# Will this change to a Trainium2 kernel pass its check?

The kernel runs 3 model parts in a row (lintf, moonenc, read2) on the 8 cores of one Trainium2 chip. It is written with Tile and Bass and kept as a source tree under src/, which a build step joins into one file. The check builds it, runs it in the instruction-level simulator with the race detector on, and compares the outputs with a reference. The source before the change passes.

## The change

~~~diff
--- a/src/common/stream.py
+++ b/src/common/stream.py
@@ -1,9 +1,18 @@
 from src.common.core import whole
 RING = 16
+VECTORS = 5
 class Stream:
     def __init__(self, k):
         self.k = k
         self.ring = [k.tc.alloc_semaphore(f"load{r}") for r in range(RING)]
+        self.own = [k.tc.alloc_semaphore(f"vector{r}") for r in range(VECTORS)]
+    def vectors(self, name, loads):
+        k, done = self.k, {}
+        with k.tc.tile_critical(name=name, done=done):
+            for n, (tensor, dst, src) in enumerate(loads):
+                k.nc.gpsimd.dma_start(out=dst, in_=src).then_inc(self.own[n], 16)
+                done[(self.own[n], 16)] = [tensor]
+            whole(done)
     def run(self, name, first, loads, pace=0, queues=1):
         k, done = self.k, {}
         with k.tc.tile_critical(name=name, done=done):
--- /dev/null
+++ b/src/common/warm.py
@@ -0,0 +1,14 @@
+from src.common.core import whole
+def inline(k, bank, count):
+    ident = k.const.ident
+    wide = ident[:].rearrange("p (o n) -> p o n", o=1).to_broadcast([128, 4, 128])
+    for _ in range(count):
+        put = k.nc.tensor.matmul(k.banks[bank][:].rearrange("p (o n) -> p o n", o=4), ident[:], wide, start=True, stop=True)
+    return put
+def run(k, bank, count):
+    done = {}
+    with k.tc.tile_critical(name="warm", done=done):
+        inline(k, bank, count).then_inc(k.e0, 1)
+        done[(k.e0, 1)] = [k.const.ident, k.banks[bank]]
+        whole(done)
+
--- a/src/lintf/attend.py
+++ b/src/lintf/attend.py
@@ -38,8 +38,8 @@
 def scalar(k, t):
     for i in range(6):
         norm1.evacuate(k, t, i)
-        if i in (2, 3):
-            for n in (0, 1) if i == 2 else (2, 3):
+        if i in (1, 2):
+            for n in (0, 1) if i == 1 else (2, 3):
                 fold.weights(k, t, n)
     qkv.scalar(k, t)
     for n in range(6, 12):
@@ -49,7 +49,7 @@
 def vector(k, t):
     for i in range(7):
         norm1.stats(k, t, i)
-        if i == 4:
+        if i == 5:
             for n in range(4, 8):
                 fold.weights(k, t, n)
             fold.biases(k, t)
--- a/src/lintf/finish.py
+++ b/src/lintf/finish.py
@@ -1,23 +1,28 @@
 from src.common.core import Alu, whole
 from src.lintf.config import OWN
-def run(k, t, x):
-    nc, done, c, b = k.nc, {}, k.const, k.banks
+def half(k, t, c, done):
+    nc, cols = k.nc, slice(512 * c, 512 * c + 512)
+    out = k.banks[c][:OWN, :]
+    nc.tensor.matmul(out, k.const.ones[:1, :OWN], k.const.b_mdown[:, cols], start=True, stop=False)
+    for r in range(8):
+        put = nc.tensor.matmul(out, k.const.ident[:OWN, :OWN], t.part[:, r, cols], start=False, stop=r == 7)
+    put.then_inc(k.mm, 1)
+    nc.vector.wait_ge(k.mm, 1)
+    nc.vector.tensor_tensor(t.y0[c][:], out, t.res[:, cols], op=Alu.add).then_inc(k.mm_d, 1)
+    done[(k.mm, 1)] = [t.part, k.const.ones, k.const.b_mdown, k.const.ident, k.banks[c]]
+    done[(k.mm_d, 1)] = [t.y0[c], t.res, k.banks[c]]
+def first(k, t, x):
+    done = {}
     with k.tc.tile_critical(name="lintf_finish", done=done):
-        for half in range(2):
-            cols = slice(512 * half, 512 * half + 512)
-            out = b[half][:OWN, :]
-            nc.tensor.matmul(out, c.ones[:1, :OWN], c.b_mdown[:, cols], start=True, stop=False)
-            for r in range(8):
-                put = nc.tensor.matmul(out, c.ident[:OWN, :OWN], t.part[:, r, cols], start=False, stop=r == 7)
-            put.then_inc(k.mm, 1)
-            if half == 0:
-                nc.tensor.nop().then_inc(k.pace, 1)
-            nc.vector.wait_ge(k.mm, half + 1)
-            nc.vector.tensor_tensor(t.y0[:, cols], out, t.res[:, cols], op=Alu.add).then_inc(k.mm_d, 1)
-        nc.vector.drain()
-        nc.vector.tensor_copy(x[:], t.y0[:, :416]).then_inc(k.e0, 1)
-        done[(k.mm, 2)] = [t.part, c.ones, c.b_mdown, c.ident, b[0], b[1]]
-        done[(k.mm_d, 2)] = [t.y0, t.res, b[0], b[1]]
-        done[(k.e0, 1)] = [t.y0, x]
+        half(k, t, 0, done)
+        k.nc.tensor.nop().then_inc(k.pace, 1)
+        k.nc.vector.drain()
+        k.nc.vector.tensor_copy(x[:], t.y0[0][:, :416]).then_inc(k.e0, 1)
+        done[(k.e0, 1)] = [t.y0[0], x]
+        whole(done)
+def second(k, t):
+    done = {}
+    with k.tc.tile_critical(name="lintf_rest", done=done):
+        half(k, t, 1, done)
         whole(done)
 
--- a/src/lintf/layer.py
+++ b/src/lintf/layer.py
@@ -21,13 +21,17 @@
             gain += exchange.scatter(cc, 0, t.part[16 * i:16 * i + 16], t.yp[i][:], "R (S a) n -> S a R n")
         exchange.arrived(cc, 0, gain, t.part)
 def finish(k, t, x):
-    last.run(k, t, x)
+    last.first(k, t, x)
+def rest(k, t):
+    last.second(k, t)
 def give(k, t):
-    every = k.nc.dram_tensor("y0_rows", [8, 96, 1024], BF)
+    every = k.nc.dram_tensor("y0_rows", [8, 96, 2, 512], BF)
     with exchange.open_(k, 1, every) as cc:
-        gain = exchange.gather(cc, 0, every[:], t.y0[:], "R p n -> S R p n")
+        gain = 0
+        for c in range(2):
+            gain += exchange.gather(cc, 0, every[:, :, c, :], t.y0[c][:], "R p n -> S R p n")
         exchange.arrived(cc, 0, gain, every)
-    return every
+    return every.rearrange("r p c n -> r p (c n)")
 def store(k, every, out):
     exchange.store_rows(k, every, out)
 
--- a/src/lintf/outproj.py
+++ b/src/lintf/outproj.py
@@ -1,4 +1,4 @@
-from src.common import constants, flips, norms
+from src.common import constants, flips, norms, warm
 from src.common.core import Alu, whole
 from src.lintf.config import EPS, KT, OWN
 FLIP_BANKS = (2, 3)
@@ -47,13 +47,14 @@
         multiply(k, t)
         residual(k, t)
         normalize(k, t)
+        warm.inline(k, 4, 10)
         flip(k, t)
         keep(k, t)
         norms.finish(k, done, 1, t.res)
         done[(k.mm, 2)] = [t.mixA, t.w_o, c.ones, c.b_o, b[0], b[1]]
         done[(k.mm_d, 2)] = [t.xr, t.res, b[0], b[1]]
         done[(k.e0, 1)] = [t.res, t.h2, k.norm.root, k.norm.shift]
-        done[(k.flip, 2)] = [t.h2, c.ident, b[2], b[3]]
+        done[(k.flip, 2)] = [t.h2, c.ident, b[2], b[3], b[4]]
         done[(k.flip_a, 1)] = [t.h2T[0], c.late_f, b[2]]
         done[(k.flip_d, 1)] = [t.h2T[1], c.late_f, b[3]]
         whole(done)
--- a/src/lintf/plan.py
+++ b/src/lintf/plan.py
@@ -24,13 +24,14 @@
         ("mix", "live", 13856, (128, 6, 128), BF),
         ("mixT", "live", 15392, (128, 8, 6, 16), BF),
         ("mixA", "live", 16928, (128, 8, 96), BF),
-        ("res", "live", 18464, (96, 1024), F32),
-        *((f"h2T{c}", "live", 22560 + 768 * c, (128, 4, 96), BF) for c in range(2)),
-        ("xr", "live", 24096, (96, 1024), BF),
-        ("h2", "live", 26144, (96, 1024), BF),
-        ("y0", "flip", 16384, (96, 1024), BF),
+        ("res", "live", 20128, (96, 1024), F32),
+        *((f"h2T{c}", "live", 24224 + 768 * c, (128, 4, 96), BF) for c in range(2)),
+        ("xr", "live", 25760, (96, 1024), BF),
+        ("h2", "live", 27808, (96, 1024), BF),
+        *((f"y0_{c}", "flip", 16384 + 1024 * c, (96, 512), BF) for c in range(2)),
     ])
     t.x = [getattr(t, f"x{i}") for i in range(6)]
+    t.y0 = [t.y0_0, t.y0_1]
     t.h2A, t.h2T = [t.h2A0, t.h2A1], [t.h2T0, t.h2T1]
     t.yp = [getattr(t, f"yp{i}") for i in range(6)]
     return t
--- a/src/moonenc/attend.py
+++ b/src/moonenc/attend.py
@@ -47,7 +47,7 @@
         outproj.run(k, t, l)
         mlp.run(k, t, l)
         norms.finish(k, done, 1, t.x)
-        done[(k.flip, 4)] = [t.h, t.mix, c.ident, b[5], b[7]]
+        done[(k.flip, 4)] = [t.h, t.mix, c.ident, b[5], b[6], b[7]]
         done[(k.flip_a, 2)] = [t.mT, t.hT, c.late_f, b[7]]
         done[(k.flip_d, 2)] = [t.mT, t.hT, c.late_f, b[5]]
         done[(k.mm, 1)] = [t.mT, weight(t, "w_o", l)]
--- a/src/moonenc/enter.py
+++ b/src/moonenc/enter.py
@@ -1,7 +1,7 @@
 from src.common import flips, norms
 from src.common.core import Alu, whole
 from src.moonenc import norm
-from src.moonenc.config import HEAD, HEADS, KP, KT, OWN, TURN, WIDTH
+from src.moonenc.config import AUG, HEAD, HEADS, KP, KT, OWN, PAD, TURN, WIDTH
 from src.moonenc.plan import weight
 ORDER = "kvq"
 FLIP_BANKS = (3, 4)
@@ -32,16 +32,29 @@
     hd = (t.hd_k, t.hd_q)[n]
     k.nc.tensor.wait_ge(k.top, n + 1)
     k.nc.tensor.wait_ge(k.exp, n + 1)
+    if n:
+        k.nc.tensor.wait_ge(k.e0, 1)
     blocks = [hd[:, 2 * p:2 * p + 2, :].rearrange("p h e -> p (h e)") for p in range(4)]
     flips.flip(k, FLIP_BANKS[n], blocks, OWN).then_inc(k.flip, 1)
-def keep(k, t, n):
-    src = k.half(FLIP_BANKS[n])[:, :4 * OWN].rearrange("p (k t) -> p k t", k=4)
-    k.nc.scalar.wait_ge(k.flip, 3 + n)
-    flips.copy_out(k.nc.scalar, (t.kT, t.qT)[n][:], src).then_inc(k.flip_a, 1)
+def keep_keys(k, t):
+    src = k.half(FLIP_BANKS[0])[:, :4 * OWN].rearrange("p (k t) -> p k t", k=4)
+    k.nc.scalar.wait_ge(k.flip, 3)
+    flips.copy_out(k.nc.scalar, t.kT[:], src).then_inc(k.flip_a, 1)
+def keep_queries(k, t):
+    for u, (engine, event) in enumerate(((k.nc.scalar, k.flip_a), (k.nc.vector, k.flip_d))):
+        rows = slice(PAD * u, PAD * u + PAD)
+        src = k.half(FLIP_BANKS[1])[rows, :4 * OWN].rearrange("p (k t) -> p k t", k=4)
+        engine.wait_ge(k.flip, 4)
+        flips.copy_out(engine, t.qT[rows, u::2, :], src).then_inc(event, 1)
+def clear(k, t):
+    k.nc.gpsimd.memset(t.hd_q[:, :, HEAD:AUG], 0.0).then_inc(k.e0, 1)
+    k.nc.gpsimd.wait_ge(k.mm, 3)
+    k.nc.gpsimd.memset(t.qM[:], 0.0).then_inc(k.e1, 1)
 def run(k, t, l):
     nc, done, c, b = k.nc, {}, k.const, k.banks
     with k.tc.tile_critical(name=f"moon_enter{l}", done=done):
         norm.run(k, t, "moonenc_g_a", l, 0, 0, 0)
+        clear(k, t)
         norm.ready(k, 0, 0)
         for n in range(3):
             project(k, t, l, n)
@@ -50,17 +63,20 @@
         flip(k, t, 0)
         nc.scalar.wait_ge(k.mm, 2)
         nc.scalar.copy(t.v[:, :, :HEAD], b[1][:OWN, :WIDTH].rearrange("p (h e) -> p h e", h=HEADS)).then_inc(k.val_a, 1)
-        keep(k, t, 0)
+        keep_keys(k, t)
         turn(k, t, 1)
         rest(k, t, 1)
         flip(k, t, 1)
-        keep(k, t, 1)
+        keep_queries(k, t)
         norms.finish(k, done, 1, t.x)
-        done[(k.flip, 4)] = [t.h, t.hd_k, t.hd_q, c.ident, b[3], b[4], b[5], b[7]]
+        done[(k.flip, 4)] = [t.h, t.hd_k, t.hd_q, c.ident, b[3], b[4], b[5], b[6], b[7]]
         done[(k.flip_a, 1)] = [b[7]]
         done[(k.flip_a, 2)] = [t.kT, b[3]]
         done[(k.flip_a, 3)] = [t.hT, c.late_f, t.qT, b[4]]
-        done[(k.flip_d, 1)] = [t.hT, c.late_f, b[5]]
+        done[(k.flip_d, 1)] = [b[5]]
+        done[(k.flip_d, 2)] = [t.hT, c.late_f, t.qT, b[4]]
+        done[(k.e0, 1)] = [t.hd_q]
+        done[(k.e1, 1)] = [t.qM]
         done[(k.mm, 3)] = [t.hT, *(weight(t, "w_" + n, l) for n in "qkv"), b[0], b[1], b[2]]
         done[(k.low, 2)] = [t.tab, b[0], b[2]]
         done[(k.top, 2)] = [t.turn, t.hd_k, t.hd_q]
--- a/src/moonenc/norm.py
+++ b/src/moonenc/norm.py
@@ -1,5 +1,6 @@
-from src.common import constants, flips, norms
+from src.common import constants, flips, norms, warm
 from src.moonenc.config import EPS, KP, KT, OWN
+WARM = 8
 BANKS = (7, 5)
 def run(k, t, gain, l, flipped, left_a, left_d):
     nc = k.nc
@@ -7,6 +8,7 @@
     norms.stats(k, 0, t.x[:], OWN, EPS)
     norms.shift(k, 0, OWN)
     norms.scale(k, 0, t.h[:], t.x[:], OWN)
+    warm.inline(k, 6, WARM)
     nc.tensor.wait_ge(k.scaled, 1)
     for g in range(2):
         nc.tensor.wait_ge((k.flip_a, k.flip_d)[g], (left_a, left_d)[g])
--- a/src/moonenc/plan.py
+++ b/src/moonenc/plan.py
@@ -21,11 +21,11 @@
         ("mx", "live", 13280, (96, 8, 2), F32),
         ("inv", "live", 13344, (96, 8), F32),
         ("kT", "live", 13376, (128, 4, 96), BF),
-        ("qT", "live", 14144, (128, 4, 96), BF),
-        ("qM", "live", 14912, (128, 4, 96), BF),
+        ("qT", "live", 14144, (128, 8, 96), BF),
         ("v", "live", 15680, (96, 8, 53), BF),
         ("h", "live", 16544, (96, 416), BF),
-        ("hT", "live", 17376, (128, 4, 96), BF),
+        ("hT", "live", 17696, (128, 4, 96), BF),
+        ("qM", "live", 16544, (128, 8, 96), BF),
         ("x", "live", 18464, (96, 416), F32),
         ("mix", "live", 26272, (96, 416), BF),
         ("mT", "live", 27104, (KP, 4, 96), BF),
--- a/src/moonenc/prepare.py
+++ b/src/moonenc/prepare.py
@@ -8,13 +8,14 @@
                 put = nc.gpsimd.tensor_copy(t.tab[:, j, :, e], t.raw[:, j, :])
         put.then_inc(k.e0, 1)
         nc.gpsimd.memset(t.hd_q[:], 0.0)
+        nc.gpsimd.memset(t.qT[:], 0.0)
         nc.gpsimd.memset(t.hd_k[:], 0.0)
-        nc.gpsimd.memset(t.v[:], 1.0)
-        nc.gpsimd.memset(t.hT[96:, 3, :], 1.0).then_inc(k.e1, 1)
+        nc.gpsimd.memset(t.v[:], 1.0).then_inc(k.e1, 1)
         nc.gpsimd.wait_ge(k.e1, 1)
+        nc.gpsimd.memset(t.hT[96:, 3, :], 1.0)
         nc.gpsimd.memset(t.hd_k[:, :, HEAD:HEAD + 1], 1.0).then_inc(k.e1, 1)
         done[(k.e0, 1)] = [t.tab, t.raw]
-        done[(k.e1, 2)] = [t.hd_q, t.hd_k, t.v, t.hT]
+        done[(k.e1, 2)] = [t.hd_q, t.qT, t.hd_k, t.v, t.hT]
         whole(done)
 assert KP >= 96
 
--- a/src/moonenc/scores.py
+++ b/src/moonenc/scores.py
@@ -3,11 +3,10 @@
 from src.moonenc.config import HEAD, OWN, PAD
 def multiply(k, t, n):
     p, u, half = n // 4, n % 2, n // 2 % 2
-    rows = slice(PAD * u, PAD * u + HEAD)
     if n >= 3:
         k.nc.tensor.wait_ge(k.score_d, n - 2)
     out = k.banks[n % 3][:OWN, :384].rearrange("p (r t) -> p r t", r=4)
-    k.nc.tensor.matmul(out, t.qT[rows, p, :], t.kA[rows, 4 * half:4 * half + 4, p, :], start=True, stop=True).then_inc(k.score, 1)
+    k.nc.tensor.matmul(out, t.qT[:, 2 * p + u, :], t.kA[:, 4 * half:4 * half + 4, p, :], start=True, stop=True).then_inc(k.score, 1)
     if n == 8:
         k.nc.tensor.nop().then_inc(k.pace, 1)
 def maximum(k, t, n):
@@ -25,5 +24,8 @@
     flips.flip(k, 7, [t.hd_q[:, 2 * p:2 * p + 2, :].rearrange("p h e -> p (h e)")], OWN).then_inc(k.flip, 1)
 def keep(k, t, p):
     k.nc.scalar.wait_ge(k.flip, p + 1)
-    flips.copy_out(k.nc.scalar, t.qM[:, p, :], k.half(7)[:, :OWN]).then_inc(k.flip_a, 1)
+    for u in range(2):
+        rows = slice(PAD * u, PAD * u + PAD)
+        put = flips.copy_out(k.nc.scalar, t.qM[rows, 2 * p + u, :], k.half(7)[rows, :OWN])
+    put.then_inc(k.flip_a, 1)
 
--- a/src/moonenc/weigh.py
+++ b/src/moonenc/weigh.py
@@ -1,18 +1,17 @@
 from src.common.core import Act, Alu
-from src.moonenc.config import AUG, HEAD, HEADS, OWN, PAD, SCALE
+from src.moonenc.config import AUG, HEAD, HEADS, OWN, SCALE
 def order(k, t, p):
     src = t.kA[:, :, p, :].rearrange("p r (i a) -> p i r a", i=6)
     k.nc.gpsimd.tensor_copy(t.kB[:, p].rearrange("p i (r a) -> p i r a", r=8), src).then_inc(k.e0, 1)
 def multiply(k, t, n):
     p, u, half = n // 4, n % 2, n // 2 % 2
-    rows = slice(PAD * u, PAD * u + AUG)
     k.nc.tensor.wait_ge(k.flip_a, p + 1)
     k.nc.tensor.wait_ge(k.e0, p + 1)
     if n >= 3:
         k.nc.tensor.wait_ge(k.exp, n - 2)
     for j in range(3):
         i = 3 * half + j
-        put = k.nc.tensor.matmul(k.banks[3 + n % 3][:, OWN * j:OWN * j + OWN], t.kB[rows, p, i, :], t.qM[rows, p, :],
+        put = k.nc.tensor.matmul(k.banks[3 + n % 3][:, OWN * j:OWN * j + OWN], t.kB[:, p, i, :], t.qM[:, 2 * p + u, :],
                                  start=True, stop=True)
     put.then_inc(k.mm, 1)
 def exp(k, t, n):
--- a/src/schedule.py
+++ b/src/schedule.py
@@ -1,4 +1,4 @@
-from src.common import constants, core, norms, stream
+from src.common import constants, core, norms, stream, warm
 from src.lintf import layer as lintf
 from src.lintf import plan as lintf_plan
 from src.moonenc import layer as moonenc
@@ -17,8 +17,8 @@
 def program(k, lt, mt, rt, ins, outs):
     weights = stream.Stream(k)
     tables = read2_plan.table_loads(rt, ins)
-    first = lintf_plan.first_loads(lt, ins) + constants.early_loads(k.const, ins)
-    n = weights.run("load_first", 0, first, queues=2)
+    weights.vectors("load_vectors", constants.early_loads(k.const, ins))
+    n = weights.run("load_first", 0, lintf_plan.first_loads(lt, ins), queues=2)
     pid = k.nc.sync.partition_id()
     norms.prepare(k)
     constants.prepare(k)
@@ -26,34 +26,39 @@
     small = lintf_plan.own_loads(lt, ins, pid) + constants.late_loads(k.const, ins) + moonenc_plan.angle_loads(mt, ins, pid)
     n = weights.run("load_small", n, small)
     lintf.attend_and_share(k, lt)
+    warm.run(k, 3, 14)
     constants.turn_late(k)
     lintf.project_and_share(k, lt)
+    warm.run(k, 4, 20)
     n = weights.run("load_moon0", n, moonenc_plan.mlp_loads(mt, ins, 0), pace=1)
     n = weights.run("load_table2", n, tables[2:4], pace=2)
     lintf.expand_and_share(k, lt)
     table.run(k, rt, 2)
+    moonenc_prepare.run(k, mt)
     lintf.finish(k, lt, mt.x)
     n = weights.run("load_table4", n, tables[4:], pace=3)
-    moonenc_prepare.run(k, mt)
     moonenc.enter_and_share(k, mt, 0)
+    lintf.rest(k, lt)
     table.run(k, rt, 3)
+    table.run(k, rt, 4)
     moonenc.attend(k, mt, 0)
     every = lintf.give(k, lt)
     moonenc.tail(k, mt, 0)
     n = weights.run("load_moon1", n, moonenc_plan.mlp_loads(mt, ins, 1) + tables[:2] + moonenc_plan.qkvo_loads(mt, ins, 1), pace=4)
     moonenc.enter_and_share(k, mt, 1)
-    table.run(k, rt, 4)
+    table.run(k, rt, 5)
+    table.run(k, rt, 0)
     moonenc.attend(k, mt, 1)
     moonenc.tail(k, mt, 1)
     n = weights.run("load_read", n, read2_plan.mlp_loads(rt, ins), pace=5)
     lintf.store(k, every, outs[0])
     moonenc.round_rows(k, mt)
     read2.enter_and_share(k, rt, mt.y1)
-    table.run(k, rt, 5)
+    table.run(k, rt, 1)
     read2.gate_and_share(k, rt)
-    table.run(k, rt, 0)
+    warm.run(k, 4, 8)
     read2.norm_and_share(k, rt)
-    table.run(k, rt, 1)
+    warm.run(k, 4, 12)
     every = moonenc.give(k, mt)
     read2.read_and_share(k, rt)
     moonenc.store(k, every, outs[1])
~~~

## Review

The first question is which files make up src/, so that the placement of memory, the semaphores and the schedule can be located.

~~~text
$ wc -l src/*
    1 src/NAME
  206 src/build.py
   33 src/common/arena.py
   86 src/common/constants.py
   30 src/common/core.py
   13 src/common/exchange.py
   17 src/common/flips.py
   48 src/common/norms.py
   20 src/common/stream.py
   82 src/lintf/attend.py
    8 src/lintf/config.py
   22 src/lintf/finish.py
   25 src/lintf/fold.py
   32 src/lintf/layer.py
   42 src/lintf/mix.py
   56 src/lintf/mlp.py
   19 src/lintf/norm1.py
   59 src/lintf/outproj.py
   51 src/lintf/plan.py
   53 src/lintf/qkv.py
   36 src/lintf/scores.py
   13 src/main.py
   57 src/moonenc/attend.py
    9 src/moonenc/config.py
   69 src/moonenc/enter.py
   27 src/moonenc/layer.py
   35 src/moonenc/mlp.py
   23 src/moonenc/norm.py
   22 src/moonenc/outproj.py
   57 src/moonenc/plan.py
   19 src/moonenc/prepare.py
   28 src/moonenc/scores.py
   37 src/moonenc/weigh.py
   10 src/read2/config.py
   36 src/read2/enter.py
   41 src/read2/gate.py
   27 src/read2/layer.py
   36 src/read2/merge.py
   36 src/read2/outnorm.py
   55 src/read2/plan.py
  122 src/read2/readout.py
   33 src/read2/table.py
   60 src/schedule.py
 1791 total
~~~

The listing shows 43 files; the three plan.py files and src/common/arena.py are likely places for the placement of memory. The question now is which byte ranges and groups src/moonenc/plan.py gives to hT, qM, h, x and its neighbours.

~~~text
$ cat -n src/moonenc/plan.py | sed -n '1,57p'
1	import concourse.bass as bass
2	from src.common.core import BF, F32
3	from src.moonenc.config import KP
4	def place(k):
5	    rows = [(f"w_{n}{l}", "moon", 3328 * j, (KP, 4, 416), BF) for j, n in enumerate("qkvo") for l in range(2)]
6	    for l in range(2):
7	        at = 13312 + 24960 * l
8	        rows += [
9	            (f"w_up{l}", "moon", at, (KP + 1, 4, 1664), BF),
10	            (f"w_dn{l}", "moon", at + 13312, (128, 13, 416), BF),
11	            (f"b_dn{l}", "moon", at + 24128, (1, 416), BF),
12	        ]
13	    return k.arena.place_all("moon", rows + [
14	        ("kA", "live", 0, (128, 8, 4, 96), BF),
15	        ("vA", "live", 6144, (128, 6, 8, 53), BF),
16	        ("hd_k", "live", 11232, (96, 8, 64), BF),
17	        ("hd_q", "live", 12256, (96, 8, 64), BF),
18	        ("turn", "live", 20128, (96, 4, 8, 16, 2), F32),
19	        ("kB", "live", 20128, (128, 4, 6, 128), BF),
20	        ("gT", "live", 20128, (128, 13, 96), BF),
21	        ("mx", "live", 13280, (96, 8, 2), F32),
22	        ("inv", "live", 13344, (96, 8), F32),
23	        ("kT", "live", 13376, (128, 4, 96), BF),
24	        ("qT", "live", 14144, (128, 4, 96), BF),
25	        ("qM", "live", 14912, (128, 4, 96), BF),
26	        ("v", "live", 15680, (96, 8, 53), BF),
27	        ("h", "live", 16544, (96, 416), BF),
28	        ("hT", "live", 17376, (128, 4, 96), BF),
29	        ("x", "live", 18464, (96, 416), F32),
30	        ("mix", "live", 26272, (96, 416), BF),
31	        ("mT", "live", 27104, (KP, 4, 96), BF),
32	        ("pT", "live", 27872, (128, 4, 3, 96), BF),
33	        ("tab", "live", 30528, (96, 2, 16, 2), F32),
34	        ("raw", "live", 30784, (96, 2, 16), BF),
35	        ("y1", "live", 16544, (96, 416), BF),
36	    ])
37	def weight(t, name, l):
38	    return getattr(t, f"{name}{l}")
39	def loads(t, ins, l):
40	    return qkvo_loads(t, ins, l) + mlp_loads(t, ins, l)
41	def qkvo_loads(t, ins, l):
42	    out = []
43	    for n in "kvqo":
44	        w = weight(t, f"w_{n}", l)
45	        out.append((w, w[:], ins[f"moonenc_w_{n}"][l].rearrange("(p k) n -> p k n", p=KP)))
46	    return out
47	def mlp_loads(t, ins, l):
48	    up, dn, bd = (weight(t, n, l) for n in ("w_up", "w_dn", "b_dn"))
49	    return [
50	        (up, up[:KP], ins["moonenc_w_up"][l].rearrange("(p k) n -> p k n", p=KP)),
51	        (up, up[KP:, 3, :], ins["moonenc_b_up"][l].rearrange("(o n) -> o n", o=1)),
52	        (dn, dn[:], ins["moonenc_w_down"][l].rearrange("(k p) n -> p k n", p=128)),
53	        (bd, bd[:], ins["moonenc_b_down"][l].rearrange("(o n) -> o n", o=1)),
54	    ]
55	def angle_loads(t, ins, pid):
56	    return [(t.raw, t.raw[16 * i:16 * i + 16, j, :], ins[n][bass.ds(pid * 16 + 128 * i, 16), :])
57	            for j, n in enumerate(("moonenc_cos", "moonenc_sin")) for i in range(6)]
~~~

The listing named src/common/arena.py with 33 lines. The question is how a group name and an offset become an SBUF address, and what the arena itself verifies about overlaps between tiles.

~~~text
$ cat -n src/common/arena.py | sed -n '1,33p'
1	from concourse import mybir
2	BF, F32 = mybir.dt.bfloat16, mybir.dt.float32
3	SIZE = {BF: 2, F32: 4}
4	REGIONS = {
5	    "const": (0, 6400),
6	    "moon": (6400, 64512),
7	    "table": (70912, 55296),
8	    "flip": (126208, 55296),
9	    "live": (181504, 31328),
10	}
11	TOTAL = 212832
12	BANKS = 8
13	class Arena:
14	    def __init__(self, nc):
15	        self.nc, self.base, self.placed = nc, -(-nc.sbuf_base // 32) * 32, {}
16	        self.slab = nc.sbuf_tensor("slab", [128, TOTAL // 4], F32)
17	        self.slab.__enter__()
18	    def close(self):
19	        self.slab.__exit__(None, None, None)
20	    def place(self, name, region, at, shape, dtype):
21	        first, size = REGIONS[region]
22	        need = SIZE[dtype]
23	        for n in shape[1:]:
24	            need *= n
25	        assert at % 32 == 0 and at + need <= size, f"{name}: {at} + {need} bytes in {region} ({size})"
26	        assert name not in self.placed, name
27	        self.placed[name] = self.nc.alloc_sbuf_tensor_at(name, list(shape), dtype, offset=self.base + first + at)
28	        return self.placed[name]
29	    def place_all(self, prefix, rows):
30	        out = type(prefix, (), {})()
31	        for name, region, at, shape, dtype in rows:
32	            setattr(out, name, self.place(f"{prefix}_{name}", region, at, shape, dtype))
33	        return out
~~~

The arena places every tile with alloc_sbuf_tensor_at, so overlaps are left to the caller. The listing named src/lintf/plan.py with 51 lines. The question is which tiles lie near the moved res, h2T, xr and h2 and near the split y0 tiles.

~~~text
$ cat -n src/lintf/plan.py | sed -n '1,51p'
1	import concourse.bass as bass
2	from src.common.core import BF, F32
3	def place(k):
4	    t = k.arena.place_all("lintf", [
5	        *((f"x{i}", "table", 2048 * i, (128, 1024), BF) for i in range(6)),
6	        ("hT", "table", 12288, (128, 8, 768), BF),
7	        ("w_qkv", "table", 24576, (128, 3, 8, 128), BF),
8	        ("h", "table", 30720, (128, 3, 1024), BF),
9	        ("elu", "table", 36864, (128, 4, 384), F32),
10	        ("w_g", "table", 43008, (128, 3, 8, 128), BF),
11	        ("row", "table", 49152, (1, 1, 128), F32),
12	        ("rows", "table", 49664, (1, 2, 128), BF),
13	        ("w_o", "flip", 0, (128, 8, 1024), BF),
14	        ("w_up", "flip", 16384, (128, 8, 512), BF),
15	        ("w_dn", "flip", 24576, (128, 4, 1024), BF),
16	        *((f"h2A{c}", "flip", 32768 + 6144 * c, (128, 8, 4, 96), BF) for c in range(2)),
17	        ("hidT", "flip", 45056, (128, 4, 6, 128), BF),
18	        ("qT", "flip", 51200, (128, 768), BF),
19	        ("kT", "flip", 52736, (128, 768), BF),
20	        ("part", "flip", 0, (96, 8, 1024), BF),
21	        ("sT", "live", 0, (128, 2, 2688), BF),
22	        *((f"yp{i}", "live", 2048 * i, (128, 1024), BF) for i in range(6)),
23	        ("va", "live", 12288, (128, 6, 2, 65), BF),
24	        ("mix", "live", 13856, (128, 6, 128), BF),
25	        ("mixT", "live", 15392, (128, 8, 6, 16), BF),
26	        ("mixA", "live", 16928, (128, 8, 96), BF),
27	        ("res", "live", 18464, (96, 1024), F32),
28	        *((f"h2T{c}", "live", 22560 + 768 * c, (128, 4, 96), BF) for c in range(2)),
29	        ("xr", "live", 24096, (96, 1024), BF),
30	        ("h2", "live", 26144, (96, 1024), BF),
31	        ("y0", "flip", 16384, (96, 1024), BF),
32	    ])
33	    t.x = [getattr(t, f"x{i}") for i in range(6)]
34	    t.h2A, t.h2T = [t.h2A0, t.h2A1], [t.h2T0, t.h2T1]
35	    t.yp = [getattr(t, f"yp{i}") for i in range(6)]
36	    return t
37	def first_loads(t, ins):
38	    x = ins["lintf_x"]
39	    loads = [(t.x[i], t.x[i][:], x[128 * i:128 * i + 128, :]) for i in range(6)]
40	    for j, n in enumerate(("w_q", "w_k", "w_v")):
41	        loads.append((t.w_qkv, t.w_qkv[:, j], ins["lintf_" + n].rearrange("(p k) n -> p k n", p=128)))
42	    return loads
43	def later_loads(t, ins):
44	    loads = []
45	    for w, n, order, parts in ((t.w_o, "w_o", "(k p)", 4), (t.w_up, "w_mup", "(p k)", 2), (t.w_dn, "w_mdown", "(k p)", 2)):
46	        src = ins["lintf_" + n].rearrange(f"{order} n -> p k n", p=128)
47	        step = src.shape[1] // parts
48	        loads += [(w, w[:, c * step:(c + 1) * step, :], src[:, c * step:(c + 1) * step, :]) for c in range(parts)]
49	    return loads
50	def own_loads(t, ins, pid):
51	    return [(t.xr, t.xr[16 * i:16 * i + 16, :], ins["lintf_x"][bass.ds(pid * 16 + 128 * i, 16), :]) for i in range(6)]
~~~

The plans and the diff show moon turn at live 20128 to 24224 (4*8*16*2*4 = 4096 bytes), exactly the new res range, and qM at 16544 to 18080 over h (16544 to 17376) and hT (17696 to 18464). Hazards: res overwritten by turn before lintf_rest reads it, qM against h and hT, bank 6 and bank 4 warm-ups. Which instructions write turn in src/moonenc/enter.py?

~~~text
$ cat -n src/moonenc/enter.py | sed -n '1,69p'
1	from src.common import flips, norms
2	from src.common.core import Alu, whole
3	from src.moonenc import norm
4	from src.moonenc.config import HEAD, HEADS, KP, KT, OWN, TURN, WIDTH
5	from src.moonenc.plan import weight
6	ORDER = "kvq"
7	FLIP_BANKS = (3, 4)
8	def project(k, t, l, n):
9	    w = weight(t, "w_" + ORDER[n], l)
10	    for kk in range(KT):
11	        put = k.nc.tensor.matmul(k.banks[n][:OWN, :WIDTH], t.hT[:KP, kk, :], w[:, kk, :], start=kk == 0, stop=kk == KT - 1)
12	    put.then_inc(k.mm, 1)
13	def turn(k, t, n):
14	    nc, z = k.nc, k.banks[2 * n][:OWN, :WIDTH].rearrange("p (h e) -> p h e", h=HEADS)[:, :, :TURN]
15	    hd, shape = (t.hd_k, t.hd_q)[n], [OWN, HEADS, TURN]
16	    by = [t.turn[:, 2 * n + j].rearrange("p h d e -> p h (d e)") for j in range(2)]
17	    nc.vector.wait_ge(k.mm, 1 + 2 * n)
18	    for j in range(2):
19	        table = t.tab[:, j:j + 1].rearrange("p o d e -> p o (d e)").to_broadcast(shape)
20	        put = nc.vector.tensor_tensor(by[j], z, table, op=Alu.mult)
21	    put.then_inc(k.low, 1)
22	    nc.vector.drain()
23	    cos, sin = t.turn[:, 2 * n], t.turn[:, 2 * n + 1]
24	    out = hd[:, :, :TURN].rearrange("p h (d e) -> p h d e", e=2)
25	    nc.vector.tensor_tensor(out[:, :, :, 0], cos[:, :, :, 0], sin[:, :, :, 1], op=Alu.subtract)
26	    nc.vector.tensor_tensor(out[:, :, :, 1], cos[:, :, :, 1], sin[:, :, :, 0], op=Alu.add).then_inc(k.top, 1)
27	def rest(k, t, n):
28	    z = k.banks[2 * n][:OWN, :WIDTH].rearrange("p (h e) -> p h e", h=HEADS)
29	    k.nc.scalar.wait_ge(k.low, n + 1)
30	    k.nc.scalar.copy((t.hd_k, t.hd_q)[n][:, :, TURN:HEAD], z[:, :, TURN:]).then_inc(k.exp, 1)
31	def flip(k, t, n):
32	    hd = (t.hd_k, t.hd_q)[n]
33	    k.nc.tensor.wait_ge(k.top, n + 1)
34	    k.nc.tensor.wait_ge(k.exp, n + 1)
35	    blocks = [hd[:, 2 * p:2 * p + 2, :].rearrange("p h e -> p (h e)") for p in range(4)]
36	    flips.flip(k, FLIP_BANKS[n], blocks, OWN).then_inc(k.flip, 1)
37	def keep(k, t, n):
38	    src = k.half(FLIP_BANKS[n])[:, :4 * OWN].rearrange("p (k t) -> p k t", k=4)
39	    k.nc.scalar.wait_ge(k.flip, 3 + n)
40	    flips.copy_out(k.nc.scalar, (t.kT, t.qT)[n][:], src).then_inc(k.flip_a, 1)
41	def run(k, t, l):
42	    nc, done, c, b = k.nc, {}, k.const, k.banks
43	    with k.tc.tile_critical(name=f"moon_enter{l}", done=done):
44	        norm.run(k, t, "moonenc_g_a", l, 0, 0, 0)
45	        norm.ready(k, 0, 0)
46	        for n in range(3):
47	            project(k, t, l, n)
48	        turn(k, t, 0)
49	        rest(k, t, 0)
50	        flip(k, t, 0)
51	        nc.scalar.wait_ge(k.mm, 2)
52	        nc.scalar.copy(t.v[:, :, :HEAD], b[1][:OWN, :WIDTH].rearrange("p (h e) -> p h e", h=HEADS)).then_inc(k.val_a, 1)
53	        keep(k, t, 0)
54	        turn(k, t, 1)
55	        rest(k, t, 1)
56	        flip(k, t, 1)
57	        keep(k, t, 1)
58	        norms.finish(k, done, 1, t.x)
59	        done[(k.flip, 4)] = [t.h, t.hd_k, t.hd_q, c.ident, b[3], b[4], b[5], b[7]]
60	        done[(k.flip_a, 1)] = [b[7]]
61	        done[(k.flip_a, 2)] = [t.kT, b[3]]
62	        done[(k.flip_a, 3)] = [t.hT, c.late_f, t.qT, b[4]]
63	        done[(k.flip_d, 1)] = [t.hT, c.late_f, b[5]]
64	        done[(k.mm, 3)] = [t.hT, *(weight(t, "w_" + n, l) for n in "qkv"), b[0], b[1], b[2]]
65	        done[(k.low, 2)] = [t.tab, b[0], b[2]]
66	        done[(k.top, 2)] = [t.turn, t.hd_k, t.hd_q]
67	        done[(k.exp, 2)] = [t.hd_k, t.hd_q, b[0], b[2]]
68	        done[(k.val_a, 1)] = [t.v, b[1]]
69	        whole(done)
~~~

The schedule in the diff shows finish as one section before enter, where the change puts lintf_rest after enter. The question is how src/lintf/finish.py reads res and writes y0 in the source before the change.

~~~text
$ cat -n src/lintf/finish.py | sed -n '1,22p'
1	from src.common.core import Alu, whole
2	from src.lintf.config import OWN
3	def run(k, t, x):
4	    nc, done, c, b = k.nc, {}, k.const, k.banks
5	    with k.tc.tile_critical(name="lintf_finish", done=done):
6	        for half in range(2):
7	            cols = slice(512 * half, 512 * half + 512)
8	            out = b[half][:OWN, :]
9	            nc.tensor.matmul(out, c.ones[:1, :OWN], c.b_mdown[:, cols], start=True, stop=False)
10	            for r in range(8):
11	                put = nc.tensor.matmul(out, c.ident[:OWN, :OWN], t.part[:, r, cols], start=False, stop=r == 7)
12	            put.then_inc(k.mm, 1)
13	            if half == 0:
14	                nc.tensor.nop().then_inc(k.pace, 1)
15	            nc.vector.wait_ge(k.mm, half + 1)
16	            nc.vector.tensor_tensor(t.y0[:, cols], out, t.res[:, cols], op=Alu.add).then_inc(k.mm_d, 1)
17	        nc.vector.drain()
18	        nc.vector.tensor_copy(x[:], t.y0[:, :416]).then_inc(k.e0, 1)
19	        done[(k.mm, 2)] = [t.part, c.ones, c.b_mdown, c.ident, b[0], b[1]]
20	        done[(k.mm_d, 2)] = [t.y0, t.res, b[0], b[1]]
21	        done[(k.e0, 1)] = [t.y0, x]
22	        whole(done)
~~~

turn(k, t, 0) and turn(k, t, 1) write all four quarters of turn, 20128 to 24224, in moon_enter0, and lintf_rest would read res[:, 512:] (22176 to 24224) in a later section. Other hazards named so far stay open. Where do docs name overlapping tensors, stale reads and unwritten reads?

~~~text
$ grep -rnE 'stale|overlap|another tensor|unwritten|uninit|alloc_sbuf_tensor_at|program order' docs
(library or docs, not printed)
~~~

The grep in docs pointed to programming-models/02-tile.md lines 48, 154, 157 and 160. How does Tile order accesses to two tensors on shared bytes?

~~~text
$ cat -n docs/trainium-docs/programming-models/02-tile.md | sed -n '140,185p'
(library or docs, not printed)
~~~

enter.py takes its first counts from norm.run, whose shape in the source is not yet seen. The question is which events src/moonenc/norm.py uses and who writes hT there.

~~~text
$ cat -n src/moonenc/norm.py | sed -n '1,23p'
1	from src.common import constants, flips, norms
2	from src.moonenc.config import EPS, KP, KT, OWN
3	BANKS = (7, 5)
4	def run(k, t, gain, l, flipped, left_a, left_d):
5	    nc = k.nc
6	    gains = constants.column(k, gain, 4 * l)
7	    norms.stats(k, 0, t.x[:], OWN, EPS)
8	    norms.shift(k, 0, OWN)
9	    norms.scale(k, 0, t.h[:], t.x[:], OWN)
10	    nc.tensor.wait_ge(k.scaled, 1)
11	    for g in range(2):
12	        nc.tensor.wait_ge((k.flip_a, k.flip_d)[g], (left_a, left_d)[g])
13	        blocks = [t.h[:, n::KT] for n in (2 * g, 2 * g + 1)]
14	        flips.flip(k, BANKS[g], blocks, OWN).then_inc(k.flip, 1)
15	        engine = (nc.scalar, nc.vector)[g]
16	        engine.wait_ge(k.flip, flipped + g + 1)
17	        for j in range(2):
18	            n = 2 * g + j
19	            put = flips.gain_out(engine, t.hT[:KP, n, :], k.half(BANKS[g])[:KP, j * OWN:(j + 1) * OWN], gains[:KP, n:n + 1])
20	        put.then_inc((k.flip_a, k.flip_d)[g], 1)
21	def ready(k, left_a, left_d):
22	    k.nc.tensor.wait_ge(k.flip_a, left_a + 1)
23	    k.nc.tensor.wait_ge(k.flip_d, left_d + 1)
~~~

In the diff's schedule lintf.rest is written after moonenc.enter_and_share for layer 0, so its Vector read of res is written behind the turn writes of moon_enter0, which are on Vector too. Does the race detector or simulator report such a read itself, or do only values differ? The question goes to the simulator stubs in lib, for names that mention an initialized state, a poison, or a generation of a tensor that a read is compared with.

~~~text
$ grep -rnE 'poison|is_init|initiali[sz]ed (memory|read|SBUF|bytes)|read_before_write|undefined read|tensor_id|generation' lib/concourse
(library or docs, not printed)
~~~

The warm-up in norm.run writes bank 6. The question is which lines in src/ call a norm.run, and which name bank 6, so that an omission in a done map would be seen.

~~~text
$ grep -rnE 'norm\.run|b\[6\]|banks\[6\]|half\(6\)' src
src/moonenc/weigh.py:28:            put = k.nc.tensor.matmul(k.banks[6][:OWN, AUG * h:AUG * h + AUG], t.pT[:, u + 2 * (i // 3), i % 3, :], t.vA[:, i, h, :],
src/moonenc/weigh.py:32:    nc, ps = k.nc, k.banks[6][:OWN, :AUG * HEADS].rearrange("p (h e) -> p h e", h=HEADS)
src/moonenc/mlp.py:20:    norm.run(k, t, "moonenc_g_m", l, 2, 1, 1)
src/moonenc/enter.py:44:        norm.run(k, t, "moonenc_g_a", l, 0, 0, 0)
src/moonenc/attend.py:27:        done[(k.pv, 4)] = [t.pT, t.vA, b[6]]
src/moonenc/attend.py:28:        done[(k.pv_d, 1)] = [t.mix, t.inv, b[6]]
src/read2/layer.py:15:        outnorm.run(k, t)
src/read2/readout.py:119:    done[(k.top, 3)] = [t.sums, t.alpha, b[6], b[7]]
src/lintf/fold.py:14:        put = nc.tensor.matmul(k.banks[6][:1, :128], k.const.early[:, 8 + n:9 + n], t.w_qkv[:, 2, n, :], start=n == 0, stop=n == KT - 1)
src/lintf/fold.py:20:    nc.vector.tensor_tensor(t.row[:, 0, :], k.banks[6][:1, :128], c.b_v[:], op=Alu.add)
src/lintf/attend.py:68:    done[(k.e1, 2)] = [t.w_qkv, c.early, c.bias, c.early_f, c.b_v, t.row, t.rows, b[6], b[7]]
src/lintf/attend.py:72:    done[(k.val, 2)] = [t.hT, t.w_g, c.ones, t.rows, b[2], b[6]]
src/lintf/attend.py:77:    done[(k.val_a, 2)] = [t.va, b[2], b[6]]
src/lintf/attend.py:81:    done[(k.pv, 2)] = [t.sT, t.va, b[2], b[6]]
src/lintf/attend.py:82:    done[(k.pv_d, 2)] = [t.mix, k.norm.st, b[2], b[6]]
~~~

The stubs are in lib/concourse/bass_interp_rust.pyi. What does the interpreter do with a read of bytes last written through another tensor?

~~~text
$ cat -n lib/concourse/bass_interp_rust.pyi | sed -n '438,490p'
(library or docs, not printed)
~~~

By bass_interp_rust.pyi lines 461 to 463, with check_uninitialized_reads on, which is its default, reading bytes that are unwritten or that another tensor wrote last raises. Still open are the moonenc_prepare, table and warm.run moves. Does the run fail at the late read of res?

## Verdict

1. The change moves lintf res from live 18464 to 20128, and splits finish so that columns 512 to 1023 are added in lintf_rest, after moon_enter0.
2. Before, lintf_finish read both halves of res (finish.py line 16) ahead of enter.
3. Now res is 20128 to 24224 (1024*4 bytes). moon turn also starts at 20128 and takes 4*8*16*2*4 = 4096 bytes. Its second half, 22176 to 24224, is res[:, 512:].
4. turn(k, t, 0) and turn(k, t, 1) write all four slices of turn (enter.py lines 16 to 26) on Vector. The read in half(k, t, 1) is also on Vector, later; in the written order the old residual is gone by then. With check_uninitialized_reads at its default, the interpreter raises on a read of bytes that another tensor wrote last.
5. qM over h and hT: the memset waits for mm 3, after the flips of h and the projections on Tensor; the ones row at 18272 lies above qM's end, 18080. This is closed in the section.
6. Bank 6: attend.py line 27 and the new done lists name it. Bank 4 is named in outproj.
7. The moves of moonenc_prepare, table.run and warm.run were not fully followed and stay open; the read of res weighs most.

Forecast: bad read.

## The check

~~~text
tile_stack_lintf_moonenc_read2.py: 42 modules, 1686 lines
E   concourse.bass_interp.WorkerFailure: Worker process crashed during simulation: 1 (exit code 1), 2 (exit code 1), 3 (exit code 1), 4 (exit code 1), 5 (exit code 1), 6 (exit code 1), 7 (exit code 1), 8 (exit code 1)
E   Worker 1 raised RuntimeError: Attempt to read data for sbuf tensor timed_kernel/lintf_res_145 (id: 58) accessed memory that's potentially conflicting with
E     - timed_kernel/moon_turn_170 (debug: Some(OpDebugInfo(OpDebugInfoData { op_name: None, tensorizer_id: None, filename: Some("tile_stack_lintf_moonenc_read2.py"), lineno: Some(30), bass_funcname: Some("common_arena__Arena.place"), kernel_name: Some("test_tile_stack_lintf_moonenc_read2:timed_kernel"), 
E    [len(self.mem_ids) = 151]
E   caused by RuntimeError: in instruction I-1486: OpDebugInfo(OpDebugInfoData { op_name: None, tensorizer_id: None, filename: Some("tile_stack_lintf_moonenc_read2.py"), lineno: Some(681), bass_funcname: Some("lintf_finish__half"), kernel_name: Some("test_tile_stack_lintf_moonenc_read2:timed_kernel"), 
E   (The other workers' errors are in this exception's `raised`, and on stderr.)
1 failed
~~~

## Finding the cause

The run showed that the late read of res fails: workers 1 to 8 crashed, and worker 1 names lintf_res read after moon_turn. What exact lines does the changed src/lintf/plan.py hold, and which live offsets above 20128 do the lintf tiles take?

~~~text
$ cat -n src/lintf/plan.py | sed -n '20,38p'
20	        ("part", "flip", 0, (96, 8, 1024), BF),
21	        ("sT", "live", 0, (128, 2, 2688), BF),
22	        *((f"yp{i}", "live", 2048 * i, (128, 1024), BF) for i in range(6)),
23	        ("va", "live", 12288, (128, 6, 2, 65), BF),
24	        ("mix", "live", 13856, (128, 6, 128), BF),
25	        ("mixT", "live", 15392, (128, 8, 6, 16), BF),
26	        ("mixA", "live", 16928, (128, 8, 96), BF),
27	        ("res", "live", 20128, (96, 1024), F32),
28	        *((f"h2T{c}", "live", 24224 + 768 * c, (128, 4, 96), BF) for c in range(2)),
29	        ("xr", "live", 25760, (96, 1024), BF),
30	        ("h2", "live", 27808, (96, 1024), BF),
31	        *((f"y0_{c}", "flip", 16384 + 1024 * c, (96, 512), BF) for c in range(2)),
32	    ])
33	    t.x = [getattr(t, f"x{i}") for i in range(6)]
34	    t.y0 = [t.y0_0, t.y0_1]
35	    t.h2A, t.h2T = [t.h2A0, t.h2A1], [t.h2T0, t.h2T1]
36	    t.yp = [getattr(t, f"yp{i}") for i in range(6)]
37	    return t
38	def first_loads(t, ins):
~~~

The failing instruction is in lintf_finish half. Moving res within live would change its neighbours in time, so who reads and writes the lintf tiles h2T, xr and h2 anywhere in src/?

~~~text
$ grep -rnE 't\.h2T|t\.xr|t\.h2\b|h2T' src
src/lintf/layer.py:13:        gains = [exchange.gather(cc, c, t.h2A[c][:], t.h2T[c][:], "R p k t -> S p R k t") for c in range(2)]
src/lintf/plan.py:28:        *((f"h2T{c}", "live", 24224 + 768 * c, (128, 4, 96), BF) for c in range(2)),
src/lintf/plan.py:35:    t.h2A, t.h2T = [t.h2A0, t.h2A1], [t.h2T0, t.h2T1]
src/lintf/plan.py:52:    return [(t.xr, t.xr[16 * i:16 * i + 16, :], ins["lintf_x"][bass.ds(pid * 16 + 128 * i, 16), :]) for i in range(6)]
src/lintf/outproj.py:17:        k.nc.vector.tensor_tensor(t.res[:, cols], k.banks[c][:OWN, :], t.xr[:, cols], op=Alu.add).then_inc(k.mm_d, 1)
src/lintf/outproj.py:24:    norms.scale(k, 0, t.h2[:, :512], t.res[:, :512], OWN)
src/lintf/outproj.py:26:    nc.vector.tensor_scalar(t.h2[:, 512:], t.res[:, 512:], n.root[:OWN, 0:1], n.shift[:OWN, 0:1],
src/lintf/outproj.py:33:        flips.flip(k, FLIP_BANKS[g], [t.h2[:, n::KT] for n in range(4 * g, 4 * g + 4)], OWN).then_inc(k.flip, 1)
src/lintf/outproj.py:41:            put = flips.gain_out(engine, t.h2T[g][:, n - 4 * g, :], k.half(FLIP_BANKS[g])[:, (n - 4 * g) * OWN:(n - 4 * g + 1) * OWN],
src/lintf/outproj.py:55:        done[(k.mm_d, 2)] = [t.xr, t.res, b[0], b[1]]
src/lintf/outproj.py:56:        done[(k.e0, 1)] = [t.res, t.h2, k.norm.root, k.norm.shift]
src/lintf/outproj.py:57:        done[(k.flip, 2)] = [t.h2, c.ident, b[2], b[3], b[4]]
src/lintf/outproj.py:58:        done[(k.flip_a, 1)] = [t.h2T[0], c.late_f, b[2]]
src/lintf/outproj.py:59:        done[(k.flip_d, 1)] = [t.h2T[1], c.late_f, b[3]]
~~~

A new place for res has to keep its bytes until lintf_rest has read them. Which lines in src/ use the moon tiles kB, pT, mT, mix, gT, tab and raw, whose live offsets lie at or above 20128?

~~~text
$ grep -rnE 't\.(kB|pT|mT|mix|gT|tab|raw)\b' src
src/common/constants.py:64:        loads.append((t.raw, t.raw[at:at + full, :width], src[:full * width].rearrange("(n p) -> n p", p=width)))
src/common/constants.py:68:                loads.append((t.raw, t.raw[at + full:at + n, copy * rest:(copy + 1) * rest], src[full * width:].rearrange("(o p) -> o p", o=1)))
src/common/constants.py:85:    nc.tensor.transpose(flipped, t.raw[:], t.ident[:ROWS, :ROWS])
src/moonenc/weigh.py:5:    k.nc.gpsimd.tensor_copy(t.kB[:, p].rearrange("p i (r a) -> p i r a", r=8), src).then_inc(k.e0, 1)
src/moonenc/weigh.py:14:        put = k.nc.tensor.matmul(k.banks[3 + n % 3][:, OWN * j:OWN * j + OWN], t.kB[:, p, i, :], t.qM[:, 2 * p + u, :],
src/moonenc/weigh.py:21:    k.nc.scalar.activation(t.pT[:, n % 4].rearrange("p i t -> p (i t)"), k.banks[3 + n % 3][:, :3 * OWN], Act.Exp, scale=SCALE).then_inc(k.exp, 1)
src/moonenc/weigh.py:27:            put = k.nc.tensor.matmul(k.banks[6][:OWN, AUG * h:AUG * h + AUG], t.pT[:, u + 2 * (i // 3), i % 3, :], t.vA[:, i, h, :],
src/moonenc/weigh.py:36:    nc.vector.tensor_tensor(t.mix[:].rearrange("p (h e) -> p h e", h=HEADS), ps[:, :, :HEAD], inv, op=Alu.mult).then_inc(k.pv_d, 1)
src/moonenc/mlp.py:16:    k.nc.scalar.activation(t.gT[:, first:last, :].rearrange("p m t -> p (m t)"), k.banks[1 + g][:, :OWN * (last - first)],
src/moonenc/mlp.py:32:            put = nc.tensor.matmul(out, t.gT[:, m, :], w[:, m, :], start=False, stop=m == 12)
src/moonenc/plan.py:56:    return [(t.raw, t.raw[16 * i:16 * i + 16, j, :], ins[n][bass.ds(pid * 16 + 128 * i, 16), :])
src/moonenc/enter.py:19:        table = t.tab[:, j:j + 1].rearrange("p o d e -> p o (d e)").to_broadcast(shape)
src/moonenc/enter.py:81:        done[(k.low, 2)] = [t.tab, b[0], b[2]]
src/moonenc/outproj.py:9:        flips.flip(k, BANKS[g], [t.mix[:, n::KT] for n in (2 * g, 2 * g + 1)], OWN).then_inc(k.flip, 1)
src/moonenc/outproj.py:13:        flips.copy_out(engine, t.mT[:, 2 * g:2 * g + 2, :], src).then_inc((k.flip_a, k.flip_d)[g], 1)
src/moonenc/outproj.py:18:        put = nc.tensor.matmul(k.banks[0][:OWN, :WIDTH], t.mT[:, kk, :], w[:, kk, :], start=kk == 0, stop=kk == KT - 1)
src/moonenc/prepare.py:8:                put = nc.gpsimd.tensor_copy(t.tab[:, j, :, e], t.raw[:, j, :])
src/moonenc/prepare.py:17:        done[(k.e0, 1)] = [t.tab, t.raw]
src/moonenc/attend.py:24:        done[(k.e0, 4)] = [t.kA, t.kB]
src/moonenc/attend.py:25:        done[(k.mm, 16)] = [t.kB, t.qM, b[3], b[4], b[5]]
src/moonenc/attend.py:26:        done[(k.exp, 16)] = [t.pT, b[3], b[4], b[5]]
src/moonenc/attend.py:27:        done[(k.pv, 4)] = [t.pT, t.vA, b[6]]
src/moonenc/attend.py:28:        done[(k.pv_d, 1)] = [t.mix, t.inv, b[6]]
src/moonenc/attend.py:50:        done[(k.flip, 4)] = [t.h, t.mix, c.ident, b[5], b[6], b[7]]
src/moonenc/attend.py:51:        done[(k.flip_a, 2)] = [t.mT, t.hT, c.late_f, b[7]]
src/moonenc/attend.py:52:        done[(k.flip_d, 2)] = [t.mT, t.hT, c.late_f, b[5]]
src/moonenc/attend.py:53:        done[(k.mm, 1)] = [t.mT, weight(t, "w_o", l)]
src/moonenc/attend.py:54:        done[(k.mm, 5)] = [t.hT, t.gT, weight(t, "w_up", l), weight(t, "w_dn", l), weight(t, "b_dn", l), c.ones, *b[:5]]
src/moonenc/attend.py:55:        done[(k.mm_a, 3)] = [t.gT, b[1], b[2], b[3]]
src/read2/readout.py:48:            put = k.nc.tensor.matmul(k.banks[bank][:, :cols.stop - cols.start], t.PT[:, n % 3, v, :], t.tab[q][:, 4 * g + v, cols],
src/read2/readout.py:118:    done[(k.pv, 12)] = [t.PT, *t.tab]
src/read2/plan.py:55:    return [(t.tab[q], t.tab[q][:], ins["read2_table"][rows * q:rows * q + rows].rearrange("(p b) n -> p b n", p=128)) for q in range(PAIRS)]
src/read2/table.py:7:        put = k.nc.tensor.transpose(bank[:, 128 * kk:128 * kk + 128], t.tab[q][:, b, 128 * kk:128 * kk + 128], k.const.ident[:])
src/read2/table.py:19:            put = nc.tensor.transpose(bank[64 * g:64 * g + 64, 128 * b:128 * b + 128], t.tab[q][:, 4 * g + b, 512:], k.const.ident[:])
src/read2/table.py:30:        done[(k.flip, 9)] = [t.tab[q], k.const.ident, *b[base:base + 4]]
src/lintf/mix.py:28:    mix = t.mix[:, 3 * c:3 * c + 3, :].rearrange("p i (h e) -> p i h e", h=2)
src/lintf/mix.py:36:        put = nc.tensor.transpose(bank[:, i * 128:i * 128 + 128], t.mix[:, 3 * c + i, :], k.const.ident[:])
src/lintf/attend.py:66:    done[(k.flip, 8)] = [t.h, c.ident, t.mix, b[0], b[1], b[2], b[3]]
src/lintf/attend.py:82:    done[(k.pv_d, 2)] = [t.mix, k.norm.st, b[2], b[6]]
~~~

The source lists show that xr and h2 end their use in lintf_project and that h2T is last read by the gather of src/lintf/layer.py line 13, before moon_enter0; kB, pT, mix and mT are first written in attend or tail, after lintf_rest. Does the check pass with res at 24224 to 28320?

The message names lintf_res read in half of lintf_finish, on bytes last written through moon_turn. The change put res at live 20128 to 24224, which is all of turn's range (4*8*16*2*4 = 4096 bytes), and it put lintf.rest behind moonenc.enter_and_share(k, mt, 0) in src/schedule.py. Before, finish.py read both halves of res in one section ahead of enter. Now first reads columns 0 to 511, moon_enter0 writes all four slices of turn on Vector, and only then does second read columns 512 to 1023 at 22176 to 24224, where turn's slices 2 and 3 lie. The two placements and the late section together set it off; a new place for res in src/lintf/plan.py, with its neighbours h2T, xr and h2 moved to make room, can likely cure it without moving the section back.

~~~diff
--- a/src/lintf/plan.py
+++ b/src/lintf/plan.py
@@ -24,10 +24,10 @@
         ("mix", "live", 13856, (128, 6, 128), BF),
         ("mixT", "live", 15392, (128, 8, 6, 16), BF),
         ("mixA", "live", 16928, (128, 8, 96), BF),
-        ("res", "live", 20128, (96, 1024), F32),
-        *((f"h2T{c}", "live", 24224 + 768 * c, (128, 4, 96), BF) for c in range(2)),
-        ("xr", "live", 25760, (96, 1024), BF),
-        ("h2", "live", 27808, (96, 1024), BF),
+        *((f"h2T{c}", "live", 20128 + 768 * c, (128, 4, 96), BF) for c in range(2)),
+        ("xr", "live", 21664, (96, 1024), BF),
+        ("res", "live", 24224, (96, 1024), F32),
+        ("h2", "live", 28320, (96, 1024), BF),
         *((f"y0_{c}", "flip", 16384 + 1024 * c, (96, 512), BF) for c in range(2)),
     ])
     t.x = [getattr(t, f"x{i}") for i in range(6)]
~~~

The kernel likely passes: res at 24224 to 28320 begins where turn ends, and its later users kB, mix, mT and pT are written after lintf_rest. h2 ends at 28320 + 2048 = 30368, below tab at 30528. Another fault of the change could still appear later in the run.

~~~text
tile_stack_lintf_moonenc_read2.py: 42 modules, 1686 lines
Relative error of output 0 in the simulator: 3.072e-03
Relative error of output 1 in the simulator: 3.531e-03
Relative error of output 2 in the simulator: 9.107e-03
1 passed
~~~

## Why

In src/lintf/plan.py the change put res at live 20128 to 24224, exactly the bytes of turn in src/moonenc/plan.py, and src/schedule.py put lintf_rest behind moon_enter0. That section writes all four slices of turn, so second read res columns 512 to 1023 where slices 2 and 3 had been written. The first run stopped in half of src/lintf/finish.py, naming lintf_res and moon_turn. With res at 24224 to 28320 and lintf_rest still late, the check passed; the patch moved h2T, xr and h2 too, and no run tried the late section with the old place of res.

In this kernel the read of res failed where turn had been written over its bytes first, and held where it came before that write or the two tiles shared no bytes.

Read before the verdict: src/moonenc/plan.py:1-57, src/common/arena.py:1-33, src/lintf/plan.py:1-51, src/moonenc/enter.py:1-69, src/lintf/finish.py:1-22, docs/trainium-docs/programming-models/02-tile.md:140-185, src/moonenc/norm.py:1-23, lib/concourse/bass_interp_rust.pyi:438-490.
